# Will this change to a Trainium2 kernel pass its check?

The kernel runs 3 model parts in a row (internlm, longf, tinymoe) on the 8 cores of one Trainium2 chip. It is written with Tile and Bass and kept as a source tree under src/, which a build step joins into one file. The check builds it, runs it in the instruction-level simulator with the race detector on, and compares the outputs with a reference. The source before the change passes.

## The change

~~~diff
--- a/src/common/exchange.py
+++ b/src/common/exchange.py
@@ -3,6 +3,9 @@
 def send(g, to, out, in_, recv, sent):
     pid, rid, mask = to
     g.remote_dma(out, in_, recv, sent, pid, rid, mask)
+PROBE = {}
+def probe(g, arm):
+    signal(g, arm, 0, PROBE[rank(arm)], PROBE["sent"])
 def port(partition):
     return partition % 32 // 4 * 2 + partition // 64
 def dealt(moves, engines, turn, rows):
@@ -16,6 +19,7 @@
         first = turn * max(1, len({p for p, _ in mine}) // 4) % len(mine)
         yield [piece for _, piece in mine[first:] + mine[:first]]
 def send_all(g, arm, moves, recv, sent, own=ALL, rows=4):
+    probe(g, arm)
     transfers = []
     for close in (True, False):
         peers = [p for p in moves if near(arm, p) == close]
--- a/src/main.py
+++ b/src/main.py
@@ -1,7 +1,7 @@
 from contextlib import nullcontext
 from types import SimpleNamespace
 from src import schedule
-from src.common import arena, consts, stream
+from src.common import arena, consts, exchange, stream
 from src.common.types import BF
 from src.internlm import plan as internlm
 from src.longf import plan as longf
@@ -36,6 +36,8 @@
     sems = {n: tc.alloc_semaphore(n, fresh=True) for n in internlm.REMOTE + longf.REMOTE + tinymoe.REMOTE}
     sems |= {n: tc.alloc_semaphore(n) for n in internlm.LOCAL + longf.LOCAL + tinymoe.LOCAL + internlm.SENT + longf.SENT + tinymoe.SENT}
     sems |= {n: tc.alloc_semaphore(n) for n in schedule.SEMAPHORES}
+    exchange.PROBE.update({r: tc.alloc_semaphore(f"probe{r}", fresh=True) for r in range(8)})
+    exchange.PROBE["sent"] = tc.alloc_semaphore("probesent")
     k.s = SimpleNamespace(**sems)
     y1 = outs[1].rearrange("(r t) (h n) -> h t r n", t=64, h=2)
     stores = {"y0": [(outs[0][:], k.t.y0)], "y1": [(y1[h], k.t.y1[64 * h : 64 * h + 64]) for h in range(2)], "y2": [(outs[2][:], k.t.y2)]}
--- a/src/tinymoe/reduce.py
+++ b/src/tinymoe/reduce.py
@@ -1,3 +1,4 @@
+from src.common import exchange
 from src.common.exchange import send_all
 from src.common.matmul import accumulate
 from src.common.routes import CORES, EIGHT, IDS, NEAR, rank
@@ -11,6 +12,15 @@
     g, t, s = k.nc.gpsimd, k.t, k.s
     for n in range(GROUPS):
         for arm in g.switch_core_id(n=IDS):
+            if n == 0:
+                g.wait_ge(s.hs, 3)
+                exchange.probe(g, arm)
+                for e in range(5):
+                    g.wait_ge(s.mu, e + 1)
+                    exchange.probe(g, arm)
+                    if e > 2:
+                        k.stream.wait(g, f"piece{10+e}")
+                        exchange.probe(g, arm)
             g.wait_ge(s.pa if n % 2 else s.pd, n // 2 + 1)
             me, moves = rank(arm), {}
             for odd in (me % 2, 1 - me % 2):
@@ -30,6 +40,8 @@
 def finish_pool(k):
     g, t, s = k.nc.gpsimd, k.t, k.s
     for arm in g.switch_core_id(n=IDS):
+        g.wait_ge(s.x6r, SUM_IN)
+        exchange.probe(g, arm)
         g.wait_ge(s.su, 1)
         me = rank(arm)
         whole, half = SLICE * me + 64 * (me % 2), SLICE * me + 128 * (1 - me % 2)
@@ -42,6 +54,10 @@
             g.wait_ge(s.x7r, EIGHT * (CORES - 1))
         else:
             g.wait_ge(s.x7s, EIGHT)
+    for arm in g.switch_core_id(n=IDS):
+        g.wait_ge(exchange.PROBE["sent"], 26 if rank(arm) < 3 else 25)
+        for r in range(8 if rank(arm) == 0 else 0):
+            g.wait_ge(exchange.PROBE[r], 26 if r < 3 else 25)
         g.wait_ge(s.su, 2)
     g.clobber_nop([g.lower_ap(t.y2)])
     g.nop().then_inc(s.y2d, 1)
~~~

## Review

The change adds probe signals, waits on s.hs, s.mu and s.x6r, and a closing count of 26 or 25. What instructions does src/tinymoe/reduce.py give the gpsimd engine, in which order, and which waits stand there before the change?

~~~text
$ cat -n src/tinymoe/reduce.py | sed -n '1,60p'
1	from src.common.exchange import send_all
2	from src.common.matmul import accumulate
3	from src.common.routes import CORES, EIGHT, IDS, NEAR, rank
4	from src.tinymoe.config import GROUPS, ROWS_OUT, SLICE, SUM_IN, SUM_OUT, TOKENS
5	from src.tinymoe.down import group
6	def copy(k, g, engine):
7	    engine.wait_ge(k.s.yy, g + 1)
8	    dve = engine is k.nc.vector
9	    (engine.tensor_copy if dve else engine.copy)(k.t.part[:, 3 * g : 3 * g + 3].rearrange("p b t -> p (b t)"), group(k, g)).then_inc(k.s.pd if dve else k.s.pa, 1)
10	def scatter_pool(k):
11	    g, t, s = k.nc.gpsimd, k.t, k.s
12	    for n in range(GROUPS):
13	        for arm in g.switch_core_id(n=IDS):
14	            g.wait_ge(s.pa if n % 2 else s.pd, n // 2 + 1)
15	            me, moves = rank(arm), {}
16	            for odd in (me % 2, 1 - me % 2):
17	                whole, lo = 3 * n + 2 * odd, 64 * odd
18	                moves[2 * n + odd] = [(t.got[:, me], t.part[:, whole], 0), (t.goth[:, me], t.part[lo : lo + 64, 3 * n + 1], 0)]
19	            send_all(g, arm, moves, s.x6r, s.x6s, NEAR)
20	def sum_pe(k):
21	    pe, t, y = k.nc.tensor, k.t, k.bank[5][0:TOKENS, 0:SLICE]
22	    pe.wait_ge(k.s.sl, 4)
23	    pe.wait_ge(k.s.x6r, SUM_IN)
24	    accumulate(pe, y[:, 0:128], ((t.got[:, r], t.ident) for r in range(CORES)))
25	    accumulate(pe, y[:, 128:SLICE], ((t.goth[:, r], t.ident[0:64, 0:64]) for r in range(CORES)), new=False).then_inc(k.s.sm, 1)
26	def sum_dve(k):
27	    k.nc.vector.wait_ge(k.s.sm, 1)
28	    k.nc.vector.tensor_copy(k.t.tb, k.bank[5][0:TOKENS, 0:SLICE]).then_inc(k.s.su, 1)
29	    k.nc.vector.tensor_copy(k.t.y2[:, 0:SLICE], k.bank[5][0:TOKENS, 0:SLICE]).then_inc(k.s.su, 1)
30	def finish_pool(k):
31	    g, t, s = k.nc.gpsimd, k.t, k.s
32	    for arm in g.switch_core_id(n=IDS):
33	        g.wait_ge(s.su, 1)
34	        me = rank(arm)
35	        whole, half = SLICE * me + 64 * (me % 2), SLICE * me + 128 * (1 - me % 2)
36	        if me:
37	            send_all(g, arm, {0: [(t.y2[:, whole : whole + 128], t.tb[:, 0:128], 0), (t.y2[:, half : half + 64], t.tb[:, 128:SLICE], 0)]}, s.x7r, s.x7s, NEAR)
38	    for arm in g.switch_core_id(n=IDS):
39	        if rank(arm) < 3:
40	            g.wait_ge(s.x5s, ROWS_OUT)
41	        if rank(arm) == 0:
42	            g.wait_ge(s.x7r, EIGHT * (CORES - 1))
43	        else:
44	            g.wait_ge(s.x7s, EIGHT)
45	        g.wait_ge(s.su, 2)
46	    g.clobber_nop([g.lower_ap(t.y2)])
47	    g.nop().then_inc(s.y2d, 1)
48	    g.wait_ge(s.x6s, SUM_OUT)
~~~

The change puts a probe inside send_all, so every caller of it adds to the counts. Which lines of src/ call send_all, signal or send, so that the closing totals of 26 and 25 can be compared with the callers?

~~~text
$ grep -rnE 'send_all|signal\(|send\(|remote_' src
src/tinymoe/reduce.py:1:from src.common.exchange import send_all
src/tinymoe/reduce.py:19:            send_all(g, arm, moves, s.x6r, s.x6s, NEAR)
src/tinymoe/reduce.py:37:            send_all(g, arm, {0: [(t.y2[:, whole : whole + 128], t.tb[:, 0:128], 0), (t.y2[:, half : half + 64], t.tb[:, 128:SLICE], 0)]}, s.x7r, s.x7s, NEAR)
src/tinymoe/enter.py:3:from src.common.exchange import send_all
src/tinymoe/enter.py:48:            send_all(g, arm, {peer: [(t.hx[:, rank(arm)], t.hown, 0)] for peer in order(rank(arm))}, s.x5r, s.x5s, NEAR)
src/internlm/deliver.py:31:            send(g, to_any(arm, 0), t.y0[128 * tile_of(me) : 128 * tile_of(me) + 128, lo : lo + n], t.yn[:, at : at + n], s.y0r, s.y0s)
src/internlm/deliver.py:32:            send(g, to_any(arm, 0), t.y0[first : first + FIRST, lo : lo + n], t.yn0[:, at : at + n], s.y0r, s.y0s)
src/internlm/gather.py:1:from src.common.exchange import send_all
src/internlm/gather.py:10:        send_all(g, arm, {peer: [(to, t.mine[:, i], 0)] for peer in order(me) if i == tile_of(peer)}, s.x1r1, s.x1s)
src/internlm/gather.py:17:        send_all(g, arm, {peer: [(to, mine[:, tile_of(peer) - 1], 0)] for peer in order(me)}, s.x1r0, s.x1s0, NEAR, 8)
src/common/routes.py:23:def for_signal(arm, peer):
src/common/exchange.py:3:def send(g, to, out, in_, recv, sent):
src/common/exchange.py:5:    g.remote_dma(out, in_, recv, sent, pid, rid, mask)
src/common/exchange.py:18:def send_all(g, arm, moves, recv, sent, own=ALL, rows=4):
src/common/exchange.py:27:    g.remote_dma_fused(transfers, local_sem=sent)
src/common/exchange.py:28:def signal(g, arm, peer, recv, sent):
src/common/exchange.py:29:    pid, rid, mask = for_signal(arm, peer)
src/common/exchange.py:30:    g.remote_sem_update(recv, sent, pid, rid, mask)
src/longf/parts.py:1:from src.common.exchange import send_all
src/longf/parts.py:20:        send_all(g, arm, moves, s.x4b, s.x4bs)
src/longf/handover.py:1:from src.common.exchange import send_all
src/longf/handover.py:11:        send_all(g, arm, {peer: [(t.lx[:, l, me % 2], t.yT[:, 0:3], 0)] for peer in order(me)[::2]}, getattr(s, f"x2r{l}"), s.x2s, NEAR)
src/longf/handover.py:19:        send_all(g, arm, {me ^ 4: inner}, s.x2h, s.x2hs)
src/longf/mlp.py:1:from src.common.exchange import send_all
src/longf/mlp.py:23:        send_all(g, arm, {peer: [own] for peer in order(me)[::2]}, s.x4r, s.x4s)
src/longf/finish.py:12:            signal(g, arm, peer, s.y1c, s.y1cs)
src/longf/finish.py:29:        send(g, to_any(arm, 0), k.t.y1[:, rank(arm)], k.t.y1b, k.s.y1r, k.s.y1s)
src/longf/scatter.py:1:from src.common.exchange import send_all
src/longf/scatter.py:12:        send_all(g, arm, moves, s.x3r, s.x3s)
~~~

Hazards so far: the 26 or 25 total may be unreachable, new waits may block gpsimd, remote queues may fill, extra semaphores may exceed the pool. Still open is which calls each core's gpsimd makes. Which lines of src/ name gpsimd, the reduce functions, and the waits on hs and mu?

~~~text
$ grep -rnE '\bs\.(hs|mu)\b|"hs"|"mu"|scatter_pool|finish_pool|gpsimd' src
src/tinymoe/experts.py:9:        pe.wait_ge(s.hs, SOURCES)
src/tinymoe/experts.py:22:    last.then_inc(s.mg if kind == "gate" else s.mu, 1)
src/tinymoe/experts.py:37:    dve.wait_ge(s.mu, e + 1)
src/tinymoe/reduce.py:10:def scatter_pool(k):
src/tinymoe/reduce.py:11:    g, t, s = k.nc.gpsimd, k.t, k.s
src/tinymoe/reduce.py:30:def finish_pool(k):
src/tinymoe/reduce.py:31:    g, t, s = k.nc.gpsimd, k.t, k.s
src/tinymoe/plan.py:30:    return [(s.mg, 1), (s.mu, 1), (s.mg, 2), (s.mu, 2), (s.dw, 1)][j - 10 : j - 9]
src/tinymoe/enter.py:44:    g, t, s = k.nc.gpsimd, k.t, k.s
src/tinymoe/enter.py:64:        dve.tensor_tensor(t.h[:, r], rows, t.gm.unsqueeze(2).to_broadcast([128, CHUNKS, ROWS]), ALU.mult).then_inc(k.s.hs, 1)
src/internlm/deliver.py:23:    g, t, s = k.nc.gpsimd, k.t, k.s
src/internlm/gather.py:5:    g, t, s = k.nc.gpsimd, k.t, k.s
src/internlm/gather.py:12:    g, t, s = k.nc.gpsimd, k.t, k.s
src/internlm/gather.py:19:    k.nc.gpsimd.wait_ge(k.s.x1s, MIX1_OUT)
src/common/consts.py:18:    g, t, con = k.nc.gpsimd, k.t, k.s.con
src/order/experts.py:34:    reduce.scatter_pool(k)
src/order/experts.py:35:    reduce.finish_pool(k)
src/order/attention.py:141:        project.sums(k, 0, half, k.nc.gpsimd)
src/order/attention.py:143:        project.sums(k, 1, half, k.nc.gpsimd)
src/order/attention.py:145:        project.sums(k, 2, half, k.nc.gpsimd)
src/order/attention.py:148:        project.sums(k, 3, half, k.nc.gpsimd)
src/order/attention.py:149:    project.sums(k, 4, 0, k.nc.gpsimd)
src/longf/parts.py:13:    g, t, s = k.nc.gpsimd, k.t, k.s
src/longf/handover.py:6:    g, t, s = k.nc.gpsimd, k.t, k.s
src/longf/handover.py:13:    g, t, s = k.nc.gpsimd, k.t, k.s
src/longf/handover.py:31:    k.nc.gpsimd.wait_ge(k.s.x2s, X_OUT)
src/longf/mlp.py:18:    g, t, s = k.nc.gpsimd, k.t, k.s
src/longf/finish.py:7:    g, s = k.nc.gpsimd, k.s
src/longf/finish.py:25:    g = k.nc.gpsimd
src/longf/scatter.py:5:    g, t, s = k.nc.gpsimd, k.t, k.s
~~~

The call sites gave the order scatter_pool then finish_pool in src/order/experts.py lines 34 and 35. The new waits ask mu up to 5 and pieces 13 and 14. When does the stream load those pieces?

~~~text
$ cat -n src/tinymoe/plan.py | sed -n '1,60p'
1	from src.common.arena import R1, R2, R4, SLOTS
2	from src.common.stream import SHORT
3	from src.common.types import BF, F32
4	from src.internlm.config import TILES
5	from src.tinymoe.config import CHUNKS, PIECES
6	PLACES = {
7	    "h": (R1 + 41600, (128, 3, 12, 32), BF), "y2": (R2 + 28288, (96, 1536), BF), "part": (R2 + 3712, (128, 12, 96), BF),
8	    "sg": (R2 + 19072, (128, 2, 4, 96), F32), "hid3": (R2 + 12928, (128, 2, 4, 96), BF),
9	    "got": (R4, (128, 8, 96), BF), "goth": (R4 + 1536, (64, 8, 96), BF), "gm": (R4 + 6400, (128, 12), BF), "gt": (R4 + 6432, (96, 5), BF),
10	    "gtf": (R4 + 6464, (96, 5), F32), "gb": (R4 + 6496, (128, 5, 96), F32), "xn": (R4 + 8416, (128, 384), BF), "hown": (R4 + 9184, (64, 12, 32), BF), "hx": (R1 + 14464, (64, 3, 12, 32), BF),
11	    "tb": (R4 + 9952, (96, 192), BF), "diag": (R2 + 3712, (96, 5, 96), BF),
12	    **{f"piece{j}": (SLOTS[j % len(SLOTS)], (128, 4, 1536) if kind == "down" else (128, 12, 512), BF) for j, (kind, _) in enumerate(PIECES)},
13	}
14	LOCAL = "gp gq rq xs hp hw hr hs mg mu sl sb hd dw yy pd pa sm su".split()
15	REMOTE = ["x5r", "x6r", "x7r"]
16	SENT = ["x5s", "x6s", "x7s"]
17	EARLY = 8
18	def room(k, j):
19	    s = k.s
20	    if j == 0:
21	        return [(s.tx, 6), (s.sq, 9)]
22	    if j < 3:
23	        return [(s.tx, 2 * TILES), (s.sq, 3 * TILES), (s.acc, TILES)]
24	    if j == 3:
25	        return [(s.pv, 10)]
26	    if j < 7:
27	        return [(s.oo, 3)]
28	    if j < 10:
29	        return [(s.lo, 1), (s.up, 3), (s.dn, 2)][: j - 6]
30	    return [(s.mg, 1), (s.mu, 1), (s.mg, 2), (s.mu, 2), (s.dw, 1)][j - 10 : j - 9]
31	def load_small(k):
32	    k.stream.load("gates", (k.t.gt, k.ins["tinymoe_gates"][:]))
33	    k.stream.load("gm", (k.t.gm, k.ins["tinymoe_g_m"].rearrange("(p c) -> p c", c=CHUNKS)))
34	def load_pieces(k, lo, hi):
35	    for j in range(lo, hi):
36	        kind, e = PIECES[j]
37	        dst, src = getattr(k.t, f"piece{j}"), k.ins["tinymoe_w_" + kind][e]
38	        if kind == "down":
39	            src, step = src.rearrange("(f p) n -> p f n", p=128), 1
40	        else:
41	            src, step = src.rearrange("(p c) n -> p c n", c=CHUNKS), 2 if j < EARLY else 4
42	        for sem, value in room(k, j):
43	            k.nc.sync.wait_ge(sem, value)
44	        k.stream.load(f"piece{j}", *((dst[:, c : c + step], src[:, c : c + step]) for c in range(0, dst.shape[1], step)), cut=SHORT // 2 if j == 0 else SHORT if j < EARLY else None)
~~~

The grep pointed to src/tinymoe/experts.py for hs and mu. What counts does experts.py give mu, and does pe need anything from gpsimd before reaching the last up piece?

~~~text
$ cat -n src/tinymoe/experts.py | sed -n '1,50p'
1	from src.common.types import ACT, ALU
2	from src.tinymoe.config import BLOCKS, CHUNKS, PIECES, SOURCES, TOKENS
3	BANK = {"gate": (3, 5), "up": (4, 6)}
4	def rows(k, kind, e):
5	    return k.bank[BANK[kind][e % 2]][:, 0 : BLOCKS * TOKENS]
6	def pe(k, kind, e):
7	    pe, t, s, j = k.nc.tensor, k.t, k.s, PIECES.index((kind, e))
8	    if j == 0:
9	        pe.wait_ge(s.hs, SOURCES)
10	        pe.wait_ge(s.ge, 3)
11	        pe.wait_ge(s.nv, 2)
12	    if e >= 2:
13	        pe.wait_ge(s.sl if kind == "gate" else s.hd, e - 1)
14	    w, acc = getattr(t, f"piece{j}"), rows(k, kind, e)
15	    parts = len(k.stream.numbers[f"piece{j}"])
16	    for n in range(parts):
17	        k.stream.wait_part(pe, f"piece{j}", n)
18	        for f in range(BLOCKS):
19	            for c in range(CHUNKS // parts * n, CHUNKS // parts * (n + 1)):
20	                y = acc[:, TOKENS * f : TOKENS * f + TOKENS]
21	                last = pe.matmul(y, w[:, c, 128 * f : 128 * f + 128], t.h[:, :, c], start=f == c == 0, stop=c == CHUNKS - 1, skip_group_check=True)
22	    last.then_inc(s.mg if kind == "gate" else s.mu, 1)
23	def silu_act(k, e):
24	    a, s = k.nc.scalar, k.s
25	    if e >= 2:
26	        a.wait_ge(s.hd, e - 1)
27	    a.wait_ge(s.mg, e + 1)
28	    a.activation(k.t.sg[:, e % 2].rearrange("p f t -> p (f t)"), rows(k, "gate", e), ACT.Silu).then_inc(s.sl, 1)
29	def hidden_dve(k, e):
30	    dve, t, s = k.nc.vector, k.t, k.s
31	    dve.wait_ge(s.sl, e + 1)
32	    gate = t.gb[:, e].unsqueeze(1).to_broadcast([128, BLOCKS, TOKENS])
33	    dve.tensor_tensor(t.sg[:, e % 2], t.sg[:, e % 2], gate, ALU.mult).then_inc(s.sb, 1)
34	    if e >= 2:
35	        dve.wait_ge(s.dw, e - 1)
36	    dve.wait_ge(s.sb, e + 1)
37	    dve.wait_ge(s.mu, e + 1)
38	    up = rows(k, "up", e).rearrange("p (f t) -> p f t", f=BLOCKS)
39	    dve.tensor_tensor(t.hid3[:, e % 2], t.sg[:, e % 2], up, ALU.mult).then_inc(s.hd, 1)
~~~

The earlier greps pointed to src/tinymoe/enter.py line 64, where hs rises by one, and line 48, a send_all on gpsimd. How many hs increments come, and does the third of them precede anything that gpsimd must do first?

~~~text
$ cat -n src/tinymoe/enter.py | sed -n '1,66p'
1	from src.common import root
2	from src.common.consts import REP
3	from src.common.exchange import send_all
4	from src.common.routes import IDS, NEAR, order, rank
5	from src.common.types import ACT, ALU
6	from src.tinymoe.config import CHUNKS, HALF, ROWS, ROWS_IN, ROWS_OUT, SOURCES
7	def owners(engine):
8	    for arm in engine.switch_core_id(n=IDS):
9	        if rank(arm) < SOURCES:
10	            yield arm
11	def squares_act(k):
12	    k.nc.scalar.wait_ge(k.s.yb, 1)
13	    k.nc.scalar.activation(k.t.xn, k.t.y1b, ACT.Square, accum_out=k.t.ln[:, 4:5]).then_inc(k.s.rq, 1)
14	def pair_pe(k):
15	    k.nc.tensor.wait_ge(k.s.rq, 1)
16	    k.nc.tensor.wait_ge(k.s.yb, 1)
17	    k.nc.tensor.matmul(k.bank[4][:, 388:389], k.t.pair, k.t.ln[:, 4:5], start=True, stop=True).then_inc(k.s.rq, 1)
18	def rms_act(k):
19	    t, rq = k.t, k.s.rq
20	    k.nc.scalar.wait_ge(rq, 2)
21	    root.act(k, rq, 2, k.bank[4][:, 388:389], t.ln[:, 5:6], t.ln[:, 6:7], 1.0 / HALF, t.eps6)
22	def scale_dve(k):
23	    k.nc.vector.wait_ge(k.s.rq, 4)
24	    k.nc.vector.tensor_scalar(k.t.xn, k.t.y1b, k.t.ln[:, 6:7], None, ALU.mult).then_inc(k.s.xs, 1)
25	def pick_pe(k):
26	    pe, t = k.nc.tensor, k.t
27	    pe.wait_ge(k.s.dd, 1)
28	    pe.wait_ge(k.s.xs, 1)
29	    columns = t.xn.rearrange("r (q c) -> r c q", c=CHUNKS)
30	    for c in range(CHUNKS):
31	        for h in range(2):
32	            out = k.bank[7][32 * h : 32 * h + 32, ROWS * c : ROWS * c + ROWS]
33	            last = pe.matmul(out, columns[:, c], t.pick[:, ROWS * h : ROWS * h + ROWS], start=True, stop=True, skip_group_check=True)
34	    last.then_inc(k.s.hp, 1)
35	    pe.wait_ge(k.s.hw, 1)
36	def picked_dve(k):
37	    k.nc.vector.wait_ge(k.s.hp, 1)
38	    k.nc.vector.tensor_copy(k.t.hown.rearrange("p c t -> p (c t)"), k.bank[7][0:64, 0 : ROWS * CHUNKS]).then_inc(k.s.hw, 1)
39	def sent_sp(k):
40	    for arm in k.nc.sync.switch_core_id(n=IDS):
41	        if rank(arm) < SOURCES:
42	            k.nc.sync.wait_ge(k.s.x5s, ROWS_OUT)
43	def pool(k):
44	    g, t, s = k.nc.gpsimd, k.t, k.s
45	    for arm in g.switch_core_id(n=IDS):
46	        if rank(arm) < SOURCES:
47	            g.wait_ge(s.hw, 1)
48	            send_all(g, arm, {peer: [(t.hx[:, rank(arm)], t.hown, 0)] for peer in order(rank(arm))}, s.x5r, s.x5s, NEAR)
49	def spread_pe(k):
50	    pe, t, s = k.nc.tensor, k.t, k.s
51	    pe.wait_ge(s.con, REP)
52	    pe.wait_ge(s.ge, 3)
53	    pe.wait_ge(s.dd, 1)
54	    pe.wait_ge(s.nv, 2)
55	    pe.wait_ge(s.x5r, ROWS_IN)
56	    for r in range(SOURCES):
57	        pe.matmul(k.bank[5 + r][:, 0 : ROWS * CHUNKS], t.rep[0:64, :], t.hx[:, r], start=True, stop=True).then_inc(s.hr, 1)
58	def gain_dve(k):
59	    dve, t = k.nc.vector, k.t
60	    k.stream.wait(dve, "gm")
61	    for r in range(SOURCES):
62	        dve.wait_ge(k.s.hr, r + 1)
63	        rows = k.bank[5 + r][:, 0 : ROWS * CHUNKS].rearrange("p (c t) -> p c t", c=CHUNKS)
64	        dve.tensor_tensor(t.h[:, r], rows, t.gm.unsqueeze(2).to_broadcast([128, CHUNKS, ROWS]), ALU.mult).then_inc(k.s.hs, 1)
~~~

The 26 and 25 totals depend on how often each send_all runs per core. What conditions and loops surround the gather calls at lines 10 and 17 in src/internlm/gather.py?

~~~text
$ grep -rnE . src/internlm/gather.py
1:from src.common.exchange import send_all
2:from src.common.routes import IDS, NEAR, order, rank
3:from src.internlm.config import FIRST, GROUP, MIX0_OUT, MIX1_OUT, tile_of
4:def pool(k, i):
5:    g, t, s = k.nc.gpsimd, k.t, k.s
6:    for arm in g.switch_core_id(n=IDS):
7:        g.wait_ge(s.me, GROUP * (i + 1))
8:        me = rank(arm)
9:        to = t.mixT[:, me].rearrange("e h t -> e (h t)")
10:        send_all(g, arm, {peer: [(to, t.mine[:, i], 0)] for peer in order(me) if i == tile_of(peer)}, s.x1r1, s.x1s)
11:def first_pool(k):
12:    g, t, s = k.nc.gpsimd, k.t, k.s
13:    for arm in g.switch_core_id(n=IDS):
14:        g.wait_ge(s.me, GROUP)
15:        me = rank(arm)
16:        to, mine = t.mixT0[:, me].rearrange("e h t -> e (h t)"), t.mine[:, 0].rearrange("e (q n) -> e q n", n=GROUP * FIRST)
17:        send_all(g, arm, {peer: [(to, mine[:, tile_of(peer) - 1], 0)] for peer in order(me)}, s.x1r0, s.x1s0, NEAR, 8)
18:def sent_pool(k):
19:    k.nc.gpsimd.wait_ge(k.s.x1s, MIX1_OUT)
20:def sent_first(k, engine):
21:    engine.wait_ge(k.s.x1s0, MIX0_OUT)
~~~

For the totals, the longf callers in handover.py, parts.py, mlp.py and scatter.py matter as well. Which loops and conditions surround send_all there?

~~~text
$ grep -rnE '^def .*pool|    for |    if |switch_core_id|send_all|signal\(|send\(' src/longf
src/longf/parts.py:1:from src.common.exchange import send_all
src/longf/parts.py:12:def pool(k, tile):
src/longf/parts.py:14:    for arm in g.switch_core_id(n=IDS):
src/longf/parts.py:17:        for peer in (p for p in order(me)[::2] if p % MATES // 2 == tile):
src/longf/parts.py:20:        send_all(g, arm, moves, s.x4b, s.x4bs)
src/longf/handover.py:1:from src.common.exchange import send_all
src/longf/handover.py:5:def pool(k):
src/longf/handover.py:7:    for arm in g.switch_core_id(n=IDS):
src/longf/handover.py:11:        send_all(g, arm, {peer: [(t.lx[:, l, me % 2], t.yT[:, 0:3], 0)] for peer in order(me)[::2]}, getattr(s, f"x2r{l}"), s.x2s, NEAR)
src/longf/handover.py:12:def halo_pool(k):
src/longf/handover.py:14:    for arm in g.switch_core_id(n=IDS):
src/longf/handover.py:19:        send_all(g, arm, {me ^ 4: inner}, s.x2h, s.x2hs)
src/longf/handover.py:30:def sent_pool(k):
src/longf/output.py:12:    for h in range(2):
src/longf/output.py:14:    for c in range(3):
src/longf/output.py:15:        for h in range(2):
src/longf/output.py:20:    for c in range(CHUNKS):
src/longf/output.py:21:        for h in range(2):
src/longf/mlp.py:1:from src.common.exchange import send_all
src/longf/mlp.py:11:    for c in range(3):
src/longf/mlp.py:17:def share_pool(k):
src/longf/mlp.py:19:    for arm in g.switch_core_id(n=IDS):
src/longf/mlp.py:23:        send_all(g, arm, {peer: [own] for peer in order(me)[::2]}, s.x4r, s.x4s)
src/longf/mlp.py:28:    if q == 0:
src/longf/mlp.py:31:    for f in range(2):
src/longf/mlp.py:35:    if q == 0:
src/longf/mlp.py:37:    for f in range(2):
src/longf/mlp.py:50:    if q == 0:
src/longf/mlp.py:51:        if tile == 0:
src/longf/mlp.py:56:        for lo, hi in parts:
src/longf/mlp.py:59:    for f in (2 * q, 2 * q + 1):
src/longf/mlp.py:60:        for lo, hi in parts:
src/longf/mlp.py:62:    if q == 2:
src/longf/project.py:8:    if n == 0:
src/longf/project.py:15:    for j, (out, left, right) in enumerate(biases):
src/longf/project.py:20:    for c in range(CHUNKS):
src/longf/finish.py:6:def ready_pool(k):
src/longf/finish.py:10:    for arm in g.switch_core_id(n=IDS):
src/longf/finish.py:11:        for peer in order(0) if rank(arm) == 0 else ():
src/longf/finish.py:12:            signal(g, arm, peer, s.y1c, s.y1cs)
(52 lines in all)
~~~

The totals also rest on constants not yet shown. What values do GROUPS, SOURCES, SUM_IN, SUM_OUT, ROWS_OUT and PIECES have in src/tinymoe/config.py?

~~~text
$ grep -rnE . src/tinymoe/config.py
1:WIDTH, FEATURES, TOKENS = 1536, 512, 96
2:EXPERTS = 5
3:CHUNKS = 12
4:BLOCKS = 4
5:SOURCES, ROWS = 3, 32
6:HALF = 384
7:SLICE = 192
8:GROUPS = 4
9:ROWS_IN, ROWS_OUT = SOURCES * 2, 8 * 2
10:SUM_IN = SUM_OUT = 8 * 4
11:PIECES = [("gate", 0), ("up", 0), ("gate", 1), ("up", 1), ("down", 0), ("gate", 2), ("up", 2), ("down", 1),
12:          ("gate", 3), ("up", 3), ("down", 2), ("gate", 4), ("up", 4), ("down", 3), ("down", 4)]
~~~

GROUPS is 4, SOURCES is 3, SUM_IN is 32 and PIECES ends with down 3 and down 4 as pieces 13 and 14. The longf listing stopped before scatter.py. Does scatter.pool call send_all once for each core or under a condition?

~~~text
$ grep -rnE . src/longf/scatter.py
1:from src.common.exchange import send_all
2:from src.common.routes import IDS, order, rank
3:from src.longf.config import FIRST_UNIT, HEADS, LOCAL_TOKEN, MATES, MIX_OUT, UNITS
4:def pool(k):
5:    g, t, s = k.nc.gpsimd, k.t, k.s
6:    for arm in g.switch_core_id(n=IDS):
7:        g.wait_ge(s.me, FIRST_UNIT + UNITS)
8:        me, moves = rank(arm), {}
9:        for peer in order(me)[::2]:
10:            heads, lo = [(h, HEADS * (me % MATES) + h) for h in range(HEADS)], LOCAL_TOKEN[peer]
11:            moves[peer] = [(t.mixo[64 * (n % 2) : 64 * (n % 2) + 64, n // 2], t.lmix[:, h, lo : lo + 64], 64 * (n % 2)) for h, n in heads]
12:        send_all(g, arm, moves, s.x3r, s.x3s)
13:def out_sp(k):
14:    k.nc.sync.wait_ge(k.s.x3s, MIX_OUT)
~~~

The earlier listings showed ready_pool and line 29 of finish.py but not the waits between. What does finish.pool wait for, and does core 0 wait for anything from other cores?

~~~text
$ grep -rnE . src/longf/finish.py
1:from src.common import layernorm
2:from src.common.exchange import send, signal
3:from src.common.routes import CORES, EIGHT, IDS, order, rank, to_any
4:from src.longf.config import HALO, MIX_OUT, PART_OUT, X1_OUT
5:from src.tinymoe.config import SUM_OUT
6:def ready_pool(k):
7:    g, s = k.nc.gpsimd, k.s
8:    g.wait_ge(s.x4s, X1_OUT)
9:    g.wait_ge(s.x4bs, PART_OUT)
10:    for arm in g.switch_core_id(n=IDS):
11:        for peer in order(0) if rank(arm) == 0 else ():
12:            signal(g, arm, peer, s.y1c, s.y1cs)
13:def pe(k):
14:    layernorm.pair_pe(k, 1)
15:def dve(k):
16:    dve, t, s = k.nc.vector, k.t, k.s
17:    dve.wait_ge(s.zz, 3)
18:    layernorm.stats_dve(k, 1, t.x1)
19:    layernorm.spread_dve(k, 1)
20:    layernorm.centre_dve(k, t.x1, t.vec[:, 2])
21:    layernorm.scale_dve(k, 1, 2, t.y1b, t.vec[:, 3]).then_inc(s.yb, 1)
22:def act(k):
23:    layernorm.deviation_act(k, 1)
24:def pool(k):
25:    g = k.nc.gpsimd
26:    for arm in g.switch_core_id(n=IDS):
27:        g.wait_ge(k.s.yb, 1)
28:        g.wait_ge(k.s.y1c, 1)
29:        send(g, to_any(arm, 0), k.t.y1[:, rank(arm)], k.t.y1b, k.s.y1r, k.s.y1s)
30:def arrived_sp(k):
31:    sp, s = k.nc.sync, k.s
32:    sp.wait_ge(s.x2hs, HALO)
33:    sp.wait_ge(s.x3s, MIX_OUT)
34:    sp.wait_ge(s.y1s, EIGHT)
35:    for arm in sp.switch_core_id(n=IDS):
36:        if rank(arm) == 0:
37:            sp.wait_ge(s.y1cs, CORES)
38:            sp.wait_ge(s.y1r, EIGHT * CORES)
39:            sp.wait_ge(s.x6s, SUM_OUT)
40:    sp.clobber_nop([sp.lower_ap(k.t.y1)])
(41 lines in all)
~~~

finish.ready_pool bypasses send_all. The repeated calls of the gpsimd programs depend on the order files. Which pool calls stand in src/order, with how many runs of gather.pool, parts.pool and enter.pool?

~~~text
$ grep -rnE 'def pool|\.pool\(|_pool\(|^PROGRAMS' src/order
src/order/experts.py:31:def pool(k):
src/order/experts.py:32:    finish.ready_pool(k)
src/order/experts.py:33:    finish.pool(k)
src/order/experts.py:34:    reduce.scatter_pool(k)
src/order/experts.py:35:    reduce.finish_pool(k)
src/order/experts.py:36:PROGRAMS = (sp, pool, pe, act, dve)
src/order/longf.py:51:def pool(k):
src/order/longf.py:52:    handover.sent_pool(k)
src/order/longf.py:53:    handover.halo_pool(k)
src/order/longf.py:54:    gather.first_pool(k)
src/order/longf.py:55:    scatter.pool(k)
src/order/longf.py:56:PROGRAMS = (sp, pool, pe, act, dve)
src/order/mlp.py:65:def pool(k):
src/order/mlp.py:66:    mlp.share_pool(k)
src/order/mlp.py:67:    parts.pool(k, 0)
src/order/mlp.py:68:    parts.pool(k, 1)
src/order/mlp.py:69:    deliver.pool(k, range(3, 8))
src/order/mlp.py:70:    enter.pool(k)
src/order/mlp.py:71:    deliver.pool(k, range(3))
src/order/mlp.py:72:PROGRAMS = (sp, pool, pe, act, dve)
src/order/attention.py:138:def pool(k):
src/order/attention.py:139:    consts.pool(k)
src/order/attention.py:146:    gather.pool(k, 1)
src/order/attention.py:150:    gather.pool(k, 2)
src/order/attention.py:151:    gather.pool(k, 3)
src/order/attention.py:152:    gather.pool(k, 4)
src/order/attention.py:153:    handover.pool(k)
src/order/attention.py:154:    gather.sent_pool(k)
src/order/attention.py:155:PROGRAMS = (consts.act, sp, pool, pe, act, dve)
~~~

The lines gave four gather.pool calls, one handover.pool, then halo, first and scatter once each. The counts are now complete: rank 0 makes 15 send_all and 9 direct probes plus enter.pool, which is 25. Ring depth was not read and stays open. Does the check stop at the wait of core 0 for 26 probes?

## Verdict

1. The change puts one signal to core 0 into send_all, nine more into reduce.py, and closing waits for 26 (ranks 0 to 2) or 25.
2. Before, finish_pool had no such counts. main.py now allocates probesent; it and PROBE[r] rise only through probe.
3. Calls per core: gather.pool four (order/attention.py 146 to 152), handover.pool one (153), halo, first and scatter three (order/longf.py 53 to 55), share and parts three (order/mlp.py 66 to 68), scatter_pool four (GROUPS 4): 15. enter.pool adds one for ranks 0 to 2; finish_pool line 36 adds one except on rank 0.
4. Direct probes: hs one, mu five, pieces two, x6r one: nine.
5. Ranks 1 and 2 reach 15+9+1+1=26, ranks 3 to 7 reach 15+9+1=25, rank 0 reaches 15+9+1=25 but waits for 26. One signal likely adds one, as finish.py signals each peer and waits y1cs for CORES. Core 0 then never passes, so y2d is not raised.
6. The new waits close: experts.py 22 raises mu five times on pe, after a wait on hs; enter.py 64 raises hs three times, after the x5r arrivals from the sends of enter.pool, which gpsimd issues before scatter_pool; pieces 13 and 14 are loaded by sync after mu 2 and dw 1; sum_pe also awaits x6r at SUM_IN.
7. Open: descriptor ring depth and the semaphore pool; weighed below the missing count.

Forecast: deadlock.

## The check

~~~text
tile_stack_internlm_longf_tinymoe.py: 44 modules, 1627 lines
E   concourse.bass_interp.DeadlockException: Deadlock detected!
Core 0 deadlocked waiting for Sem97 (barrier_Pool_Activation_PE_DVE_SP_release), sem=0 is_ge 1 in I-28253
Core 0 deadlocked waiting for Sem97 (barrier_Pool_Activation_PE_DVE_SP_release), sem=0 is_ge 1 in I-28255
Core 0 deadlocked waiting for Sem223 (probesent), sem=25 is_ge 26 in I-26173:  PL EventSemaphore wait:S[probesent]>=26  layer=timed_kernel
Core 0 deadlocked waiting for Sem97 (barrier_Pool_Activation_PE_DVE_SP_release), sem=0 is_ge 1 in I-28257
Core 0 deadlocked waiting for Sem214 (y2d), sem=0 is_ge 1 in I-27933
(cores stuck: [0, 1, 2, 3, 4, 5, 6, 7]; every core's waits and its program are in check.log)
1 failed
~~~

## Finding the cause

The run stopped with core 0 at probesent 25 where 26 is asked, as counted for rank 0. All eight cores are listed as stuck, and the result printed the waits of core 0. Which probe semaphores and counts does check.log print for the other cores?

~~~text
$ grep -rnE 'deadlocked waiting' check.log
18: Core 0 deadlocked waiting for Sem97 (barrier_Pool_Activation_PE_DVE_SP_release), sem=0 is_ge 1 in instruction I-28253
19: Core 0 deadlocked waiting for Sem97 (barrier_Pool_Activation_PE_DVE_SP_release), sem=0 is_ge 1 in instruction I-28255
20: Core 0 deadlocked waiting for Sem223 (probesent), sem=25 is_ge 26 in instruction I-26173
21: Core 0 deadlocked waiting for Sem97 (barrier_Pool_Activation_PE_DVE_SP_release), sem=0 is_ge 1 in instruction I-28257
22: Core 0 deadlocked waiting for Sem214 (y2d), sem=0 is_ge 1 in instruction I-27933
4173: Core 3 deadlocked waiting for Sem97 (barrier_Pool_Activation_PE_DVE_SP_release), sem=0 is_ge 1 in instruction I-28291
4174: Core 3 deadlocked waiting for Sem97 (barrier_Pool_Activation_PE_DVE_SP_release), sem=0 is_ge 1 in instruction I-28293
4175: Core 3 deadlocked waiting for Sem97 (barrier_Pool_Activation_PE_DVE_SP_release), sem=0 is_ge 1 in instruction I-28295
4176: Core 3 deadlocked waiting for Sem97 (barrier_Pool_Activation_PE_DVE_SP_release), sem=0 is_ge 1 in instruction I-28297
8155: Core 2 deadlocked waiting for Sem97 (barrier_Pool_Activation_PE_DVE_SP_release), sem=0 is_ge 1 in instruction I-28291
8156: Core 2 deadlocked waiting for Sem97 (barrier_Pool_Activation_PE_DVE_SP_release), sem=0 is_ge 1 in instruction I-28293
8157: Core 2 deadlocked waiting for Sem97 (barrier_Pool_Activation_PE_DVE_SP_release), sem=0 is_ge 1 in instruction I-28295
8158: Core 2 deadlocked waiting for Sem97 (barrier_Pool_Activation_PE_DVE_SP_release), sem=0 is_ge 1 in instruction I-28297
8703: Core 5 deadlocked waiting for Sem97 (barrier_Pool_Activation_PE_DVE_SP_release), sem=0 is_ge 1 in instruction I-28291
8704: Core 5 deadlocked waiting for Sem97 (barrier_Pool_Activation_PE_DVE_SP_release), sem=0 is_ge 1 in instruction I-28293
8705: Core 5 deadlocked waiting for Sem97 (barrier_Pool_Activation_PE_DVE_SP_release), sem=0 is_ge 1 in instruction I-28295
8706: Core 5 deadlocked waiting for Sem97 (barrier_Pool_Activation_PE_DVE_SP_release), sem=0 is_ge 1 in instruction I-28297
11459: Core 7 deadlocked waiting for Sem97 (barrier_Pool_Activation_PE_DVE_SP_release), sem=0 is_ge 1 in instruction I-28291
11460: Core 7 deadlocked waiting for Sem97 (barrier_Pool_Activation_PE_DVE_SP_release), sem=0 is_ge 1 in instruction I-28293
11461: Core 7 deadlocked waiting for Sem97 (barrier_Pool_Activation_PE_DVE_SP_release), sem=0 is_ge 1 in instruction I-28295
11462: Core 7 deadlocked waiting for Sem97 (barrier_Pool_Activation_PE_DVE_SP_release), sem=0 is_ge 1 in instruction I-28297
15626: Core 1 deadlocked waiting for Sem97 (barrier_Pool_Activation_PE_DVE_SP_release), sem=0 is_ge 1 in instruction I-28291
15627: Core 1 deadlocked waiting for Sem97 (barrier_Pool_Activation_PE_DVE_SP_release), sem=0 is_ge 1 in instruction I-28293
15628: Core 1 deadlocked waiting for Sem97 (barrier_Pool_Activation_PE_DVE_SP_release), sem=0 is_ge 1 in instruction I-28295
[cut]
~~~

The result names probesent at 25 of 26 on core 0 alone among the waits it printed. Which lines of src/ read or set the probe counts, so that each wait that needs a corrected number is found?

~~~text
$ grep -rnE 'PROBE|probe' src
src/tinymoe/reduce.py:17:                exchange.probe(g, arm)
src/tinymoe/reduce.py:20:                    exchange.probe(g, arm)
src/tinymoe/reduce.py:23:                        exchange.probe(g, arm)
src/tinymoe/reduce.py:44:        exchange.probe(g, arm)
src/tinymoe/reduce.py:58:        g.wait_ge(exchange.PROBE["sent"], 26 if rank(arm) < 3 else 25)
src/tinymoe/reduce.py:60:            g.wait_ge(exchange.PROBE[r], 26 if r < 3 else 25)
src/main.py:39:    exchange.PROBE.update({r: tc.alloc_semaphore(f"probe{r}", fresh=True) for r in range(8)})
src/main.py:40:    exchange.PROBE["sent"] = tc.alloc_semaphore("probesent")
src/common/exchange.py:6:PROBE = {}
src/common/exchange.py:7:def probe(g, arm):
src/common/exchange.py:8:    signal(g, arm, 0, PROBE[rank(arm)], PROBE["sent"])
src/common/exchange.py:22:    probe(g, arm)
~~~

Line 20 of check.log shows Pool of core 0 at probesent 25 of 26, and the other listed cores show waits on Sem97 alone. The grep over src/ gave lines 58 and 60 of src/tinymoe/reduce.py as the two waits on probe counts. Does the kernel pass when both use 26 for ranks 1 and 2 and 25 otherwise?

The message names probesent on core 0, 25 where line 58 of src/tinymoe/reduce.py asks 26. Rank 0 passes 15 send_all calls shared by all ranks, nine direct probes and the send_all of enter.pool: 15+9+1=25. The send_all of finish_pool stands under "if me:", so rank 0 never reaches that probe; ranks 1 and 2 reach both and get 26, ranks 3 to 7 get 25 with finish_pool alone. The change set the waits with rank(arm) < 3 and r < 3, which wrongly include rank 0. Pool of core 0 stops at line 58, so the y2d increment after it never comes, and likely the other cores hold at a barrier for that reason. Line 60 asks the same 26 of PROBE[0], which would also stay at 25.

~~~diff
--- a/src/tinymoe/reduce.py
+++ b/src/tinymoe/reduce.py
@@ -55,9 +55,9 @@
         else:
             g.wait_ge(s.x7s, EIGHT)
     for arm in g.switch_core_id(n=IDS):
-        g.wait_ge(exchange.PROBE["sent"], 26 if rank(arm) < 3 else 25)
+        g.wait_ge(exchange.PROBE["sent"], 26 if rank(arm) in (1, 2) else 25)
         for r in range(8 if rank(arm) == 0 else 0):
-            g.wait_ge(exchange.PROBE[r], 26 if r < 3 else 25)
+            g.wait_ge(exchange.PROBE[r], 26 if r in (1, 2) else 25)
         g.wait_ge(s.su, 2)
     g.clobber_nop([g.lower_ap(t.y2)])
     g.nop().then_inc(s.y2d, 1)
~~~

The kernel likely passes: each core waits for exactly the signals it issues, 25 on rank 0, 26 on ranks 1 and 2 and 25 on ranks 3 to 7, and core 0 waits for the same counts from each sender. The build already went through, so the ring depth and semaphore pool likely hold.

~~~text
tile_stack_internlm_longf_tinymoe.py: 44 modules, 1627 lines
Relative error of output 0 in the simulator: 3.439e-03
Relative error of output 1 in the simulator: 5.694e-03
Relative error of output 2 in the simulator: 6.913e-03
1 passed
~~~

The fix was run again with one part left out at a time (lines of the changed kernel):
- src/tinymoe/reduce.py:58: needed; without it: E   concourse.bass_interp.DeadlockException: Deadlock detected!
- src/tinymoe/reduce.py:60: needed; without it: E   concourse.bass_interp.DeadlockException: Deadlock detected!

## Why

The closing waits of finish_pool in src/tinymoe/reduce.py asked for more probes than rank 0 issues. Each rank passes 15 common send_all calls and nine direct probes. enter.pool adds one on ranks 0 to 2, and finish_pool adds one under "if me:", which rank 0 skips. Rank 0 thus reaches 15+9+1=25, but line 58 demanded 26 of probesent; core 0 stopped there with sem=25. Line 60 asked the same of PROBE[0]. With both set to 26 for ranks 1 and 2 and 25 otherwise, the kernel passed; leaving out either correction gave a deadlock. Before the change and in the version that passed, what finish_pool awaited of a rank's own sends matched the branches that issue them; the version that failed counted for rank 0 a probe in a send_all it skips.

Read before the verdict: src/tinymoe/reduce.py:1-60, src/tinymoe/plan.py:1-60, src/tinymoe/experts.py:1-50, src/tinymoe/enter.py:1-66.
